# Will this change to a Trainium2 kernel pass its check?

The kernel runs 3 model parts in a row (retnet, hunyuan, clip) on the 8 cores of one Trainium2 chip. It is written with Tile and Bass and kept as a source tree under src/, which a build step joins into one file. The check builds it, runs it in the instruction-level simulator with the race detector on, and compares the outputs with a reference. The source before the change passes.

## The change

~~~diff
--- a/src/hunyuan/layer.py
+++ b/src/hunyuan/layer.py
@@ -77,11 +77,12 @@
     exchanged_tiles(L)
 def project(L):
     L.heads_block = open_block(L, [L.m2, L.xown, L.Kall, L.Vall, *L.mixg], "mod2 xown keys values mix0 mix1")
-    for tt in range(NT):
-        L.before.store(tt)
     L.wm2, plan_m2 = plan_wmod(L, "w_mod2", 22 * 128, 11 * 128)
     L.wo, plan_o = plan_square(L, "w_o", rows="(p t) n -> p t n")
-    L.stream.prefetch("text", [plan_m2, plan_text(L), plan_late_vectors(L) + plan_o])
+    L.stream.prefetch("text", [plan_m2, plan_text(L), plan_late_vectors(L)])
+    for tt in range(4, NT):
+        L.before.store(tt)
+    L.stream.prefetch("w_o", [plan_o])
     text_tiles(L)
     run(L, ORDER_QKV, STEPS)
 def attention(L):
--- a/src/retnet/layer.py
+++ b/src/retnet/layer.py
@@ -52,6 +52,9 @@
     L.y = L.take("own_rows", "y", [P, NB, CW], BF)
     L.handover = Handover(L, "handover.first", NB, CW)
     L.handover.open([f"rows{b}" for b in range(NB)] + names, also)
+def store_rows(L, blocks):
+    for b in blocks:
+        L.handover.store(b)
 def hold_bulk(L):
     L.stream.hold(L.recv.values())
 def settle(L):
--- a/src/schedule.py
+++ b/src/schedule.py
@@ -16,6 +16,7 @@
     modulation_tiles(H)
     retnet.open_handover(R, ["mod01"], [H.m01])
     hunyuan.take_rows(H, R.handover, R.y)
+    retnet.store_rows(R, range(4))
     layers = {"r": (R, retnet.STEPS), "h": (H, hunyuan.STEPS)}
     weave(BETWEEN, layers)
     hunyuan.projection_tiles(H)
~~~

## Review

The diff moves the first four block stores of the handover out of project in src/hunyuan/layer.py into src/schedule.py, right after take_rows. What stands around that call in src/schedule.py, and what do the lines before and after it weave or open?

~~~text
$ cat -n src/schedule.py | sed -n '1,60p'
1	from src.clip import layer as clip
2	from src.common.order import weave
3	from src.hunyuan import layer as hunyuan
4	from src.hunyuan.plan import modulation_tiles
5	from src.retnet import layer as retnet
6	BETWEEN = """
7	h:begin0 r:U2 h:zero0 r:D1 h:vec0 r:t2 r:S0 r:U3 h:cond0 h:zero1 r:D2 r:t3 r:S1 h:zero2 r:U4 h:mod0
8	h:stats0 r:D3 h:apply0 r:t4 r:S2 h:stats1 r:U5 h:tables0 h:finish0 r:D4 h:apply1 r:t5 r:S3 h:stats2 r:D5
9	"""
10	LAST_ROWS = "h:turn0 r:S4 h:bias0 h:qkv0 h:apply2 r:S5 h:norm0 h:stats3 h:apply3"
11	def first_layer(R, H):
12	    retnet.start(R)
13	    retnet.attention(R)
14	    retnet.feed_forward(R)
15	    hunyuan.first_weights(H)
16	    modulation_tiles(H)
17	    retnet.open_handover(R, ["mod01"], [H.m01])
18	    hunyuan.take_rows(H, R.handover, R.y)
19	    layers = {"r": (R, retnet.STEPS), "h": (H, hunyuan.STEPS)}
20	    weave(BETWEEN, layers)
21	    hunyuan.projection_tiles(H)
22	    weave(LAST_ROWS, layers)
23	    retnet.hold_bulk(R)
24	def second_layer(R, H, C):
25	    hunyuan.project(H)
26	    retnet.settle(R)
27	    hunyuan.attention(H)
28	    hunyuan.output(H)
29	    hunyuan.cross(H)
30	    hunyuan.second_norm(H)
31	    clip.prefetch(C)
32	    hunyuan.up(H)
33	    clip.prepare(C)
34	def third_layer(H, C):
35	    clip.both_layers(C, hunyuan.down(H), H.handover)
~~~

The four stores now stand at line 19 before weave, which runs the retnet steps S0 to S5 only later, so a store may precede the production of y. Where is the class Handover, with its open and store, and who else calls them or names its members?

~~~text
$ grep -rnE 'andover|\.before\b' src
src/retnet/layer.py:2:from src.common.handover import Handover
src/retnet/layer.py:51:def open_handover(L, names, also):
src/retnet/layer.py:53:    L.handover = Handover(L, "handover.first", NB, CW)
src/retnet/layer.py:54:    L.handover.open([f"rows{b}" for b in range(NB)] + names, also)
src/retnet/layer.py:58:    L.handover.all_sent()
src/retnet/ffn.py:58:    L.handover.send(b, y, slice(0, CW), f"rows{b}")
src/hunyuan/layer.py:2:from src.common.handover import Handover
src/hunyuan/layer.py:58:    "mod": lambda L, _: modulate(L, L.wm01, [slice(t, D, KT) for t in range(KT)], L.before.block, L.m01, "mod01"),
src/hunyuan/layer.py:72:def take_rows(L, handover, y):
src/hunyuan/layer.py:73:    L.x, L.y, L.before = [handover.rows(tt, D) for tt in range(NT)], y, handover
src/hunyuan/layer.py:81:        L.before.store(tt)
src/hunyuan/layer.py:124:    L.handover = Handover(L, "handover.second", NT, SL)
src/hunyuan/layer.py:125:    L.down_block = L.handover.open([f"{n}{tt}" for n in ("recv", "rows") for tt in range(NT)], also=L.recv)
src/hunyuan/layer.py:135:    L.handover.all_sent()
src/hunyuan/ffn.py:81:    L.handover.send(tt, o[:], slice(0, SL), f"rows{tt}")
src/schedule.py:17:    retnet.open_handover(R, ["mod01"], [H.m01])
src/schedule.py:18:    hunyuan.take_rows(H, R.handover, R.y)
src/schedule.py:35:    clip.both_layers(C, hunyuan.down(H), H.handover)
src/common/handover.py:5:class Handover:
src/common/memory.py:22:188256  24576  handover.first        retnet.down       hunyuan.qkv
src/common/memory.py:23:113632  16896  handover.second       hunyuan.down      clip.start
src/clip/layer.py:67:def both_layers(L, before, handover):
src/clip/layer.py:68:    L.rows = handover.rows
src/clip/layer.py:70:    first = [("before", before), ("stores", handover.stores()), ("rows", normalise_rows(L)), ("open", open_up(L))]
~~~

The grep put the class at src/common/handover.py:5, the single-block store call at src/hunyuan/layer.py:81 and the send for block b at src/retnet/ffn.py:58. What does store read and write, on which engine is it issued, and what does it wait for?

~~~text
$ cat -n src/common/handover.py | sed -n '1,60p'
1	from src.common.exchange import open_block
2	from src.common.names import BF, CORES, P
3	from src.common.planner import Cost
4	from src.common.tiles import rows
5	class Handover:
6	    def __init__(self, L, area, tiles, cols):
7	        self.L, self.sources = L, []
8	        self.landed = [L.take(area, f"rows{b}", [P, CORES, cols], BF) for b in range(tiles)]
9	    def open(self, names, also=()):
10	        self.block = open_block(self.L, [*also, *self.landed], [*names, "sent"])
11	        return self.block
12	    def send(self, b, src, cols, name):
13	        self.block.share(self.landed[b][:, :, cols], src, name, sent="sent")
14	        self.sources.append(src)
15	    def all_sent(self):
16	        self.block.all_sent("sent", len(self.sources), self.sources)
17	    def rows(self, b, n):
18	        return rows(self.landed[b][:])[:, 0:n]
19	    def store(self, b):
20	        sp = self.L.nc.sync
21	        out = self.L.out[b * P:(b + 1) * P, :].rearrange("t (c d) -> t c d", c=CORES)
22	        sp.dma_start(out=out, in_=self.landed[b][:], cond=self.L.m.index(sp) == 0)
23	    def stores(self):
24	        for b, _ in enumerate(self.landed):
25	            yield Cost(("dma", 0.1), needs=[("landed", b)])
26	            self.store(b)
~~~

The same grep showed open_handover at src/retnet/layer.py:51 and all_sent at line 58. What do STEPS hold for U, D, t and S, and what do hold_bulk and settle do in relation to the handover?

~~~text
$ cat -n src/retnet/layer.py | sed -n '1,70p'
1	from src.common.exchange import open_block
2	from src.common.handover import Handover
3	from src.common.names import BF, P
4	from src.common.order import chain, run
5	from src.retnet.config import CW, EARLY, NB, ORDER_ATTN, ORDER_FFN, ORDER_LAST_MIX
6	from src.retnet.ffn import (
7	    down_part, finish, gelu, out_proj, residual, second_rms, send_x1, turn_hid, up_proj,
8	)
9	from src.retnet.loads import load_weights
10	from src.retnet.plan import attention_tiles, ffn_tiles, start_tiles
11	from src.retnet.project import evac_g, evac_v, g_proj, qk_quarter, rope, v_proj
12	from src.retnet.retention import fade_scores, norm_gate, norm_stats, scores, send_mix, share_mix, turn_mix, values
13	from src.retnet.start import startup
14	from src.retnet.stats import hold_pool, later_factors, row_stats, setup_fade, setup_tables
15	STEPS = {
16	    "f": later_factors, "W": load_weights,
17	    **{f"q{q}": qk_quarter(n) for n, q in enumerate("abcd")}, "qk": chain(*map(qk_quarter, range(4))),
18	    "v": v_proj, "g": g_proj,
19	    "rope": rope, "V": evac_v, "G": evac_g, "s": scores, "fade": fade_scores, "pv": values,
20	    "ln": norm_stats, "gate": norm_gate, "M": send_mix, "T": turn_mix, "m": share_mix, "o": out_proj, "r": residual,
21	    "O": chain(out_proj, residual), "X": send_x1, "U": chain(second_rms, up_proj, gelu),
22	    "t": turn_hid, "D": down_part, "S": finish,
23	}
24	def start(L):
25	    start_tiles(L)
26	    setup_tables(L)
27	    startup(L)
28	    hold_pool(L, 0)
29	    block = open_block(L, [L.xall], "x")
30	    hold_pool(L, 1)
31	    block.share(L.xall[:], L.xown[:], "x")
32	    L.sent_xt = block.trigger
33	    row_stats(L)
34	    setup_fade(L)
35	def attention(L):
36	    attention_tiles(L)
37	    names = [f"mix{b}" for b in L.mr] + [f"x1_{b}" for b in L.x1r]
38	    L.mix_block = open_block(L, [*L.mr.values(), *L.x1r.values()], names)
39	    run(L, ORDER_ATTN, STEPS)
40	    L.stream.hold([L.gaT, L.cols])
41	    run(L, ORDER_LAST_MIX, STEPS)
42	    L.stream.hold([L.mr[b] for b in range(NB // 2)])
43	def feed_forward(L):
44	    ffn_tiles(L)
45	    later = [b for b in L.x1r if b not in EARLY]
46	    names = [f"x1_{b}" for b in later] + [f"part{b}" for b in L.recv]
47	    L.ffn_block = open_block(L, [*(L.x1r[b] for b in later), *L.recv.values()], names)
48	    share_mix(L, NB - 1)
49	    run(L, ORDER_FFN, STEPS)
50	    L.stream.hold([*(L.mr[b] for b in range(NB // 2, NB)), *L.x1r.values()])
51	def open_handover(L, names, also):
52	    L.y = L.take("own_rows", "y", [P, NB, CW], BF)
53	    L.handover = Handover(L, "handover.first", NB, CW)
54	    L.handover.open([f"rows{b}" for b in range(NB)] + names, also)
55	def hold_bulk(L):
56	    L.stream.hold(L.recv.values())
57	def settle(L):
58	    L.handover.all_sent()
~~~

Handover.store at src/common/handover.py:19-22 issues an SP DMA from landed[b] and states no wait; the S step is finish, issued in weave. How do open_block and share in src/common/exchange.py (imported at line 1) order a reader of landed against remote writes that arrive, and does that ordering depend on program order?

~~~text
$ cat -n src/common/exchange.py | sed -n '1,80p'
1	from contextlib import ExitStack
2	from src.common.names import CHIP
3	from src.common.tiles import rows, slots
4	RING, STREAMS = 36, 4
5	class Exchange:
6	    def __init__(self, m):
7	        self.m, self.scope, self.opened = m, ExitStack(), 0
8	        m.stack.push(self.scope)
9	    def open(self, landing, names, **how):
10	        self.scope.close()
11	        how = dict(stream=f"turn{self.opened % STREAMS}" if self.opened else "first") | how
12	        cc = self.scope.enter_context(self.m.tc.collective(
13	            replica_groups=CHIP, sems=len(names) if self.opened else RING, shared_outs=[t[:] for t in landing], **how))
14	        self.opened += 1
15	        return Block(self.m, cc, names)
16	def open_block(L, landing, names, **how):
17	    return L.m.exchange.open(landing, names.split() if isinstance(names, str) else names, **how)
18	class Block:
19	    def __init__(self, m, cc, names):
20	        self.m, self.cc = m, cc
21	        self.slots = dict(zip(names, list(cc.sems)[-len(names):]))
22	    def share(self, dst, src, name, **how):
23	        self.send(slots(dst), rows(src), name, repeat="R p f -> S p R f", **how)
24	    def send(self, dst, src, name, sent=None, alone=False, **how):
25	        slot, local = self.slots[name], self.slots.get(sent)
26	        inc = self.cc.remote_dma_broadcast_einops(dst, src, remote_sem=slot, local_sem=local, **how)
27	        self.cc.wait_inc(slot, inc, acquire=[dst], block_collective=alone)
28	        self.trigger = self.cc.last_trigger
29	    def all_sent(self, sent, n, sources):
30	        inc = self.m.nc.gpsimd.remote_dma_broadcast_local_sem_inc
31	        self.cc.wait_inc(
32	            self.slots[sent], n * inc, acquire_for_writing=[t[:] for t in sources], block_collective=True)
~~~

The retnet steps at src/retnet/layer.py:15-23 map S to finish, D to down_part and t to turn_hid. For src/retnet/ffn.py, imported there at line 6: where does finish send the rows, on which engines, and which waits precede the send?

~~~text
$ cat -n src/retnet/ffn.py | sed -n '22,66p'
22	        in1=spread(L.gmT, P), op=ALU.mult,
23	    )
24	    (L.mix_block if b in EARLY else L.ffn_block).share(L.x1r[b][:], L.x1s[b][:], f"x1_{b}")
25	def second_rms(L, b):
26	    ss, mse = L.rings["ss2"].next(), L.rings["mse2"].next()
27	    L.nc.vector.reduce_sum(out=ss[:], in_=L.x1r[b][:, :, NJ * P:].bitcast(F32).rearrange("p c o -> p (c o)"), axis=AXX)
28	    mean_square(L, mse[:], ss[:])
29	    L.rs2[b] = L.rings["rs2"].next()
30	    pow_half(L, L.rs2[b][:], mse[:])
31	def up_proj(L, b):
32	    L.u_ps[b] = summed(L, "u", [P, DV], [
33	        (L.x1r[b][:, c, j * P:(j + 1) * P].bitcast(BF), L.wup[:, c, j, :]) for c in range(CORES) for j in range(NJ)])
34	def gelu(L, b):
35	    L.hid[b] = L.rings["hid"].next()
36	    L.nc.scalar.activation(L.hid[b][:], L.u_ps[b][:], ACTF.Gelu_apprx_tanh, scale=L.rs2[b][:])
37	def turn_hid(L, b):
38	    L.hidT[b] = L.rings["hidT"].next()
39	    turn_strided(L, L.bank("hidT", [P, NE, P], BF), L.hid[b], NE, L.hidT[b])
40	def down_part(L, b):
41	    part = L.rings["part"].next()
42	    for c0 in range(0, D, DV):
43	        cols = slice(c0, c0 + DV)
44	        ps = summed(L, "d", [P, DV], [(L.hidT[b][:, j, :], L.wdn[j][:, cols]) for j in range(NE)])
45	        L.nc.scalar.copy(part[:, cols], ps[:])
46	    L.ffn_block.send(L.recv[b][:], part[:], f"part{b}", rearrange="R p (S n) -> S p R n", sizes={"n": CW})
47	def finish(L, b):
48	    add, r, y = L.nc.vector.tensor_tensor, L.recv[b], L.y[:, b, :]
49	    if b < SUM_ON_PE:
50	        t = L.sums4
51	        add(out=t[:], in0=r[:, 0:4, :], in1=r[:, 4:8, :], op=ALU.add)
52	        add(out=t[:, 0:2, :], in0=t[:, 0:2, :], in1=t[:, 2:4, :], op=ALU.add)
53	        add(out=t[:, 0, :], in0=t[:, 0, :], in1=t[:, 1, :], op=ALU.add)
54	        total = t[:, 0, :]
55	    else:
56	        total = summed(L, "sum", [P, CW], [(L.ident[:], r[:, c, :]) for c in range(CORES)])[:]
57	    add(out=y, in0=total, in1=L.x1[b][:], op=ALU.add)
58	    L.handover.send(b, y, slice(0, CW), f"rows{b}")
~~~

src/retnet/ffn.py:57-58 writes y on Vector and sends block b inside step finish, and src/common/exchange.py:27 attaches the wait with acquire=[dst]. Moved stores at src/schedule.py:19 are thus issued before every send reached through weave. Where does the library define collective, shared_outs, wait_inc and acquire?

~~~text
$ grep -rnE 'shared_outs|def wait_inc|acquire_for_writing' lib/concourse
(library or docs, not printed)
~~~

Open hazards: the moved DMA reads landed[0] to landed[3] before arrival (bad read or race), and memory shared with earlier tenants of handover.first at src/common/memory.py:22. How do the docs describe shared outputs, uninitialised reads, and races of remote writes?

~~~text
$ grep -rnE 'shared_outs|ninitiali[sz]ed|unwritten|remote (write|DMA).*race|race detector' docs
(library or docs, not printed)
~~~

The lib grep pointed to lib/concourse/tile.py:692 and 727-801 for the collective and wait_inc; docs/trainium-docs/programming-models/02-tile.md:87 says that the signal permitting peers' writes must list the tile, for instance through shared_outs. Does wait_inc order an earlier local read of its acquire list, and what state does an opened shared output have before any arrival?

~~~text
$ cat -n lib/concourse/tile.py | sed -n '727,806p'
(library or docs, not printed)
~~~

Which places in lib/ name reads of uninitialised, released or overwritten tiles, so that the diagnostic can be told from a race?

~~~text
$ grep -rnE '[Uu]ninit|stale read|never written|[Uu]nwritten|poison' lib/concourse
(library or docs, not printed)
~~~

The grep of src showed src/common/memory.py:22 giving handover.first a place and a lifetime from retnet.down to hunyuan.qkv. Which other areas overlap bytes 188256 to 212832, that is 188256 plus 24576, and when do they end or start?

~~~text
$ cat -n src/common/memory.py | sed -n '1,60p'
1	STAGES = (
2	    "retnet.start retnet.attention retnet.ffn retnet.down "
3	    "hunyuan.qkv hunyuan.attention hunyuan.query hunyuan.cross hunyuan.up hunyuan.down clip.start clip.layers"
4	).split()
5	END = 212832
6	PLAN = """
7	0       256    ident                 retnet.start      clip.layers
8	
9	256     9632   retnet.keep           retnet.start      retnet.down
10	9888    24672  retnet.xts            retnet.start      retnet.down
11	34560   56320  retnet.proj           retnet.start      retnet.attention
12	34560   36864  retnet.ffn            retnet.ffn        retnet.down
13	71424   16512  retnet.x1             retnet.ffn        retnet.down
14	90880   20480  retnet.right          retnet.start      retnet.attention
15	105216  6144   retnet.hid            retnet.ffn        retnet.down
16	111360  7840   retnet.small          retnet.start      retnet.down
17	119200  11328  retnet.early          retnet.start      retnet.ffn
18	130528  32768  retnet.weights        retnet.start      retnet.ffn
19	163296  49152  retnet.landing        retnet.start      retnet.ffn
20	
21	143200  3072   own_rows              retnet.down       hunyuan.qkv
22	188256  24576  handover.first        retnet.down       hunyuan.qkv
23	113632  16896  handover.second       hunyuan.down      clip.start
24	
25	256     33728  hunyuan.heads         hunyuan.qkv       hunyuan.cross
26	33984   384    hunyuan.rstd          hunyuan.cross     hunyuan.up
27	34560   13824  hunyuan.text          hunyuan.qkv       hunyuan.attention
28	34560   11072  hunyuan.own           hunyuan.query     hunyuan.up
29	45632   2112   hunyuan.x2tok         hunyuan.query     hunyuan.down
30	48384   30976  hunyuan.w_o           hunyuan.qkv       hunyuan.query
31	48384   16896  hunyuan.w_up          hunyuan.cross     hunyuan.up
32	65280   8448   hunyuan.part          hunyuan.up        hunyuan.down
33	79360   8448   hunyuan.residual      hunyuan.query     hunyuan.up
34	88992   8288   hunyuan.qkv           retnet.down       hunyuan.attention
35	97280   6688   hunyuan.bias_rows     retnet.down       hunyuan.qkv
36	97280   15936  hunyuan.scores        hunyuan.attention hunyuan.attention
37	88992   17856  hunyuan.cross         hunyuan.query     hunyuan.cross
38	88992   5632   hunyuan.down          hunyuan.up        hunyuan.down
39	208736  2112   hunyuan.o             hunyuan.down      hunyuan.down
40	96160   2112   hunyuan.xb            hunyuan.up        hunyuan.up
41	106848  4608   hunyuan.up            hunyuan.up        hunyuan.up
42	113632  5632   hunyuan.w_mod2        hunyuan.qkv       hunyuan.qkv
43	119264  11264  hunyuan.norm          retnet.down       hunyuan.qkv
44	113632  16896  hunyuan.gathered      hunyuan.query     hunyuan.up
45	130528  12672  hunyuan.keep          retnet.down       hunyuan.down
46	146400  16896  hunyuan.hT            hunyuan.qkv       hunyuan.qkv
47	163296  11616  hunyuan.w_qkv         retnet.down       hunyuan.qkv
48	143200  30976  hunyuan.w_co          hunyuan.attention hunyuan.cross
49	174880  2112   hunyuan.mixT          hunyuan.query     hunyuan.query
50	143200  16896  hunyuan.recv          hunyuan.down      hunyuan.down
51	174912  11264  hunyuan.w_mod01       retnet.down       hunyuan.qkv
52	176992  30976  hunyuan.w_cq          hunyuan.attention hunyuan.query
53	176992  16896  hunyuan.w_mod345      hunyuan.cross     hunyuan.cross
54	193888  5632   hunyuan.gate          hunyuan.cross     hunyuan.up
55	208736  2112   hunyuan.x1b           hunyuan.query     hunyuan.query
56	176992  16896  hunyuan.w_down        hunyuan.up        hunyuan.down
57	199520  9216   hunyuan.hid           hunyuan.up        hunyuan.down
58	
59	256     20480  clip.w_qkv            hunyuan.up        clip.layers
60	20736   2560   clip.masks            hunyuan.up        clip.layers
~~~

lib/concourse/tile.py:739-741 says of buffers that the peers wrote and that acquire= names: what the core reads or writes there afterwards waits for the arrivals; it states no such wait for earlier stores. src/common/memory.py:19 and 22 put retnet.landing over all but the last 384 of the handover bytes until retnet.ffn. lib/concourse/timeline_sim.py:176 names a check of uninitialised reads. Is a read of a tile with no writer, or of another tensor's bytes, raised at build or in simulation?

~~~text
$ grep -rnE '(before (it is|being|any|it was) writ|no writer|not (been )?written|without (a|any) (prior )?write|another tensor|[Uu]ninitiali[sz]ed (read|SBUF|mem)|ReadBefore|StaleRead|reads? (of )?(unwritten|uninit))' lib/concourse
(library or docs, not printed)
~~~

The last grep did not show a build refusal. It pointed to lib/concourse/bass_interp_rust.pyi:462, where a comment describes a read check, on by default, that raises for bytes unwritten or belonging to another tensor. Still open are whether the build refuses first and whether the race detector reports first. Does the check on the changed kernel stop at the moved stores with a bad read?

## Verdict

1. The change traces store(0) to store(3) after take_rows (src/schedule.py:18) and before weave(BETWEEN).
2. Handover.store (src/common/handover.py:19-22) reads landed[b] by an SP DMA on the core with index 0 and states no wait.
3. Those rows are produced later: finish, step S (src/retnet/layer.py:22), computes y and sends it at src/retnet/ffn.py:57-58. S0 to S3 stand in BETWEEN (src/schedule.py:7-8), after the moved calls.
4. Before the change the stores stood in project, traced after both weaves. Block.send announces arrivals with acquire=[dst] (src/common/exchange.py:27), and wait_inc makes later accesses wait. The moved reads precede that marker, so no arrival wait covers them.
5. Memory: handover.first starts at 188256 (src/common/memory.py:22). Retnet.landing spans 163296 to 212448 (163296 + 49152) until retnet.ffn, line 19. The moved stores likely find old or unwritten bytes. The simulator's read check raises on either.
6. Race: open permits peers' writes, and no line read orders those writes behind the early SP reads. This is open and likely a real second fault, but the read likely runs well before the first arrival.
7. Stores 4 and later still follow the weave that holds S4 and S5. The SP order against the w_o prefetch and the lifetime end at hunyuan.qkv were not followed and stay open, with less weight.
8. A refusal at build is open too. The heaviest risk is the read before arrival, which comes out as a bad read.

Forecast: bad read.

## The check

~~~text
tile_stack_retnet_hunyuan_clip.py: 49 modules, 2855 lines
E   concourse.bass_interp.WorkerFailure: Worker process crashed during simulation: 1 (exit code 1)
E   Worker 1 raised RuntimeError: Attempt to read data for sbuf tensor rows0_259_1802 (id: 206) accessed memory that's potentially conflicting with
E     - mr3_46_619 (debug: Some(OpDebugInfo(OpDebugInfoData { op_name: None, tensorizer_id: None, filename: Some("tile_stack_retnet_hunyuan_clip.py"), lineno: Some(269), bass_funcname: Some("common_arena__Arena.place"), kernel_name: Some("test_tile_stack_retnet_hunyuan_clip:timed_kernel"), 
E    [len(self.mem_ids) = 790]
E   caused by RuntimeError: in instruction I-1811: OpDebugInfo(OpDebugInfoData { op_name: None, tensorizer_id: None, filename: Some("tile_stack_retnet_hunyuan_clip.py"), lineno: Some(1741), bass_funcname: Some("common_handover__Handover.store"), kernel_name: Some("test_tile_stack_retnet_hunyuan_clip:timed_kernel"), 
1 failed
~~~

## Finding the cause

The check did stop with a bad read: instruction I-1811 in Handover.store read rows0 over bytes of mr3. A later place for the stores must follow S0 to S3. Which DMA or prefetch calls on the SP engine (nc.sync) stand near projection_tiles, so that a waiting store ahead of them can be weighed?

~~~text
$ grep -rnE 'def projection_tiles|nc\.sync|\.prefetch\(|\.hold\(|def weave|def run' src
src/retnet/layer.py:40:    L.stream.hold([L.gaT, L.cols])
src/retnet/layer.py:42:    L.stream.hold([L.mr[b] for b in range(NB // 2)])
src/retnet/layer.py:50:    L.stream.hold([*(L.mr[b] for b in range(NB // 2, NB)), *L.x1r.values()])
src/retnet/layer.py:59:    L.stream.hold(L.recv.values())
src/retnet/start.py:21:        for engine in (L.nc.sync, L.nc.scalar):
src/hunyuan/layer.py:35:    L.stream.prefetch("first", [plan_m01, plan_wqkv(L)])
src/hunyuan/layer.py:74:def projection_tiles(L):
src/hunyuan/layer.py:82:    L.stream.prefetch("text", [plan_m2, plan_text(L), plan_late_vectors(L)])
src/hunyuan/layer.py:85:    L.stream.prefetch("w_o", [plan_o])
src/hunyuan/layer.py:93:    L.stream.prefetch("cross", [plan_cq, plan_co[:4], L.gate, plan_co[4:]])
src/schedule.py:32:    clip.prefetch(C)
src/common/handover.py:20:        sp = self.L.nc.sync
src/common/stream.py:18:        self.queues = {"bulk": nc.sync, "small": nc.scalar, "own": nc.gpsimd}
src/common/stream.py:53:            self.hold([arrived])
src/common/order.py:2:def run(L, order, steps):
src/common/order.py:6:def weave(order, layers):
src/common/planner.py:20:    def run(self, start, cost):
src/common/planner.py:57:    def run(self, strands):
src/clip/output.py:32:        engine = nc.scalar if ch is not CHUNKS[0] and b % 2 else nc.sync
src/clip/start.py:26:    die = L.m.index(L.nc.sync) // GROUP
src/clip/loads.py:12:    L.stream.prefetch("first", [load(name) for name in ("w_k", "w_v", "w_q")])
~~~

The earlier grep put take_rows at src/hunyuan/layer.py:72 and the remaining stores in project. What does project issue before and after its stores in the changed tree?

~~~text
$ cat -n src/hunyuan/layer.py | sed -n '28,100p'
28	COLS = [slice(128 * j, 128 * j + 128) for j in range(33)]
29	def begin(L, _):
30	    constants(L)
31	    norm_tiles(L)
32	    head_tiles(L)
33	def first_weights(L):
34	    L.wm01, plan_m01 = plan_wmod(L, "w_mod01", 0, 22 * 128, pieces=2)
35	    L.stream.prefetch("first", [plan_m01, plan_wqkv(L)])
36	def modulate(L, pieces, cols, block, every, name):
37	    part = L.keep("part_" + name, [P, every.shape[2]])
38	    mod_matvec(L, pieces, cols, part[:])
39	    block.share(every[:], part[:], name)
40	def finish_first(L, _):
41	    turn_early_vectors(L)
42	    L.mod01 = L.keep("mod01", [P, 22])
43	    mod_finish(L, L.m01[:], L.mod01[:], L.b01[:])
44	def finish_mod(L, every, a, b):
45	    mod_finish(L, every, L.modT[:, a * KT:b * KT], L.vec["b_mod"][:, a * KT:b * KT])
46	def output_bias(L):
47	    L.nc.vector.tensor_tensor(L.x1T[:], L.x1T[:], spread(L.vec["b_co"], OWN), ALU.add)
48	def late_loads(L):
49	    L.wm345, plan_m345 = plan_wmod(L, "w_mod345", 33 * 128, 33 * 128)
50	    L.stream.later("wm345", plan_m345 + plan_up(L), L.Vall)
51	def ffn_gate(L):
52	    finish_mod(L, L.m345[:, :, 2 * KT:3 * KT], 3, 4)
53	    split_gate(L)
54	STEPS = {
55	    "begin": begin, "zero": clear_heads,
56	    "vec": lambda L, _: L.stream.load(plan_cond(L) + bias_rows(L) + head_rows(L)), "cond": lambda L, _: silu_cond(L),
57	    "tables": lambda L, _: L.nc.scalar.preload_act_table_set("natural_log_exp_and_others"),
58	    "mod": lambda L, _: modulate(L, L.wm01, [slice(t, D, KT) for t in range(KT)], L.before.block, L.m01, "mod01"),
59	    "finish": finish_first, "stats": ln_stats, "apply": ln_apply,
60	    "turn": turn_tiles, "bias": lambda L, _: spread_qkv_bias(L), "qkv": qkv_matmul, "norm": qkv_norm, "heads": turn_head_vectors,
61	    "own": share_own_rows,
62	    "modo": lambda L: modulate(L, L.wm2, COLS[0:KT], L.heads_block, L.m2, "mod2"), "qk": qk_turn, "max": early_max,
63	    "E": exp_scores, "V": weigh_values, "M": maxima, "S": last_max, "R": max_row, "X": send_mix,
64	    "warm": lambda L, n: L.warm(n), "text": text_turn,
65	    "kv": text_kv, "kn": text_norm, "vecs": turn_vectors, "gateo": lambda L: finish_mod(L, L.m2[:], 0, 1),
66	    "base": residual_base, "mix": turn_mix, "gain": text_gain, "share": text_share,
67	    "open": lambda L: L.stream.open_gate(L.gate, L.Vall, L.nc.gpsimd), "o": o_group,
68	    "cq": cq_group, "bco": output_bias, "cn": cq_norm, "cs": cross_scores, "ct": cross_turn, "late": late_loads,
69	    "cv": cross_values, "tx": turn_mix2, "co": co_part, "gatef": ffn_gate,
70	    "modx": lambda L: modulate(L, L.wm345, COLS, L.cross_block, L.m345, "mod345"),
71	}
72	def take_rows(L, handover, y):
73	    L.x, L.y, L.before = [handover.rows(tt, D) for tt in range(NT)], y, handover
74	def projection_tiles(L):
75	    qkv_tiles(L)
76	    attention_tiles(L)
77	    exchanged_tiles(L)
78	def project(L):
79	    L.heads_block = open_block(L, [L.m2, L.xown, L.Kall, L.Vall, *L.mixg], "mod2 xown keys values mix0 mix1")
80	    L.wm2, plan_m2 = plan_wmod(L, "w_mod2", 22 * 128, 11 * 128)
81	    L.wo, plan_o = plan_square(L, "w_o", rows="(p t) n -> p t n")
82	    L.stream.prefetch("text", [plan_m2, plan_text(L), plan_late_vectors(L)])
83	    for tt in range(4, NT):
84	        L.before.store(tt)
85	    L.stream.prefetch("w_o", [plan_o])
86	    text_tiles(L)
87	    run(L, ORDER_QKV, STEPS)
88	def attention(L):
89	    run(L, ORDER_HEADS, STEPS)
90	    L.gate = L.stream.gate("heads_arrived")
91	    L.wcq, plan_cq = plan_square(L, "w_cq")
92	    L.wco, plan_co = plan_square(L, "w_co")
93	    L.stream.prefetch("cross", [plan_cq, plan_co[:4], L.gate, plan_co[4:]])
94	    L.nc.scalar.preload_act_table_set("natural_log_exp_and_others")
95	def output(L):
96	    residual_tiles(L)
97	    run(L, ORDER_OUTPUT, STEPS)
98	def cross(L):
99	    own_tiles(L)
100	    L.cross_block = open_block(L, [L.m345, *L.cAll, L.rall, L.x2tok], "first0 first1 second rstd x2tok mod345")
~~~

src/schedule.py imports weave from src/common/order.py (its line 2). Does weave trace the named steps strictly in the printed order, so that S3 is traced before weave(BETWEEN) returns?

~~~text
$ cat -n src/common/order.py | sed -n '1,50p'
1	from src.common.names import DATA
2	def run(L, order, steps):
3	    for word in order.split():
4	        name = word.rstrip("0123456789")
5	        steps[name](L, *map(int, word[len(name):]))
6	def weave(order, layers):
7	    for word in order.split():
8	        name, step = word.split(":")
9	        L, steps = layers[name]
10	        run(L, step, steps)
11	def chain(*steps):
12	    def all_of_them(L, *digits):
13	        for step in steps:
14	            step(L, *digits)
15	    return all_of_them
16	def scoped(fn):
17	    def step(L, *args, **kw):
18	        tag = fn.__name__ + "_".join(str(a) for a in args if isinstance(a, (int, str)))
19	        with L.nc.named_scope(tag):
20	            return fn(L, *args, **kw)
21	    return step
22	def after(m, later, earlier, reason="loads go between the exchanges"):
23	    m.tc.add_manual_dep(later.ins, earlier.ins.name, DATA, reason=reason)
24	def beside(m, later, earlier, reason="other quadrants of the PSUM bank"):
25	    m.tc.declare_no_dep(later.ins, earlier.ins, reason=reason)
26	def seen_by(engine, tiles):
27	    return engine.keepalive_nop([engine.lower_ap(t[:]) for t in tiles])
~~~

weave runs the steps in printed order (src/common/order.py:6-10), so S3 is traced once weave(BETWEEN) returns. S0 to S3 all stand there. The diff also splits one prefetch in two around the later stores. What do prefetch, hold and the queues in src/common/stream.py assume about order on SP?

~~~text
$ cat -n src/common/stream.py | sed -n '1,78p'
1	from contextlib import contextmanager
2	from dataclasses import dataclass
3	from src.common.names import BF, P
4	from src.common.order import after as start_after, seen_by
5	RING = 36
6	@dataclass
7	class Load:
8	    out: object
9	    src: object
10	    queue: str = "bulk"
11	    tile: object = None
12	    behind: object = None
13	class Stream:
14	    def __init__(self, m):
15	        self.m, nc = m, m.nc
16	        self.ring = [m.tc.alloc_semaphore(f"load{i}") for i in range(RING)]
17	        self.turn, self.flight = 0, []
18	        self.queues = {"bulk": nc.sync, "small": nc.scalar, "own": nc.gpsimd}
19	    @contextmanager
20	    def section(self, name, groups, done):
21	        loads = {n: group for n, group in groups.items() if isinstance(group, list)}
22	        assert len(loads) <= RING
23	        sems = {n: self.ring[(self.turn + i) % RING] for i, n in enumerate(loads)}
24	        self.turn += len(loads)
25	        for n, group in loads.items():
26	            tiles = {id(load.tile): load.tile for load in group if load.tile is not None}
27	            done[sems[n], 16 * len(group)] = list(tiles.values())
28	        with self.m.nc.named_scope("load_" + name), self.m.tc.tile_critical(name=name, done=done):
29	            for n, group in groups.items():
30	                if n not in loads:
31	                    self.queues["bulk"].wait_ge(group, 1)
32	                    continue
33	                for load in group:
34	                    queue, src = self.queues[load.queue], load.src() if callable(load.src) else load.src
35	                    if load.behind:
36	                        queue.wait_ge(sems[load.behind], 16 * len(loads[load.behind]))
37	                    queue.dma_start(out=load.out, in_=src).then_inc(sems[n], 16)
38	            yield sems
39	    def prefetch(self, name, plan):
40	        with self.section("load_" + name, dict(enumerate(plan)), {}):
41	            pass
42	    def load(self, loads, after=None, depth=None):
43	        for load in loads:
44	            one = self.queues[load.queue].dma_start(out=load.out, in_=load.src)
45	            if after is not None:
46	                start_after(self.m, one, after)
47	            if depth and len(self.flight) >= depth:
48	                start_after(self.m, one, self.flight[-depth], reason="limit the weight loads in flight")
49	            if depth:
50	                self.flight.append(one)
51	    def later(self, name, loads, arrived):
52	        with self.m.nc.named_scope("load_" + name):
53	            self.hold([arrived])
54	            self.load(loads)
55	    def hold(self, tiles):
56	        seen_by(self.queues["bulk"], tiles)
57	    def gate(self, name):
58	        return self.m.tc.alloc_semaphore(name)
59	    def open_gate(self, gate, tile, engine):
60	        seen_by(engine, [tile]).then_inc(gate, 1)
61	class Tiled:
62	    def __init__(self, L, area, n, cols, per):
63	        self.per = per
64	        cuts = [(k0, min(per, n - k0)) for k0 in range(0, n, per)]
65	        self.chunks = [(k0, k, L.at(area, area, [P, k, cols], BF, 2 * cols * k0)) for k0, k in cuts]
66	    def row(self, kt):
67	        return self.chunks[kt // self.per][2][:, kt % self.per, :]
68	    def loads(self, src):
69	        return [Load(t[:], src[:, k0:k0 + k, :], tile=t) for k0, k, t in self.chunks]
~~~

The names text and w_o are given to the two prefetch calls at src/hunyuan/layer.py:82 and 85. Where else do those names or other uses of stream names occur?

~~~text
$ grep -rnE '"text"|"w_o"|stream\.(later|gate|open_gate|load|window)' src
src/retnet/config.py:13:        "w_q": cols, "w_k": cols, "w_v": cols, "w_g": cols, "w_o": cols, "w_up": cols, "w_down": (ALL_AXES, None),
src/retnet/loads.py:37:    L.stream.load([
src/retnet/loads.py:38:        Load(L.wo[:], L.ins["w_o"].rearrange("(h p j) n -> p h j n", p=P, j=NE)),
src/hunyuan/layer.py:50:    L.stream.later("wm345", plan_m345 + plan_up(L), L.Vall)
src/hunyuan/layer.py:56:    "vec": lambda L, _: L.stream.load(plan_cond(L) + bias_rows(L) + head_rows(L)), "cond": lambda L, _: silu_cond(L),
src/hunyuan/layer.py:64:    "warm": lambda L, n: L.warm(n), "text": text_turn,
src/hunyuan/layer.py:67:    "open": lambda L: L.stream.open_gate(L.gate, L.Vall, L.nc.gpsimd), "o": o_group,
src/hunyuan/layer.py:81:    L.wo, plan_o = plan_square(L, "w_o", rows="(p t) n -> p t n")
src/hunyuan/layer.py:82:    L.stream.prefetch("text", [plan_m2, plan_text(L), plan_late_vectors(L)])
src/hunyuan/layer.py:85:    L.stream.prefetch("w_o", [plan_o])
src/hunyuan/layer.py:90:    L.gate = L.stream.gate("heads_arrived")
src/hunyuan/layer.py:114:    L.stream.later("w_down", plan_down(L), L.rall)
src/hunyuan/text.py:13:    L.memT = L.at("text", "memT", [P, 8, M_TXT], BF, 4096)
src/hunyuan/text.py:15:        tp = L.bank("text", [P, 4, 256], BF)
src/hunyuan/loads.py:26:    L.memx = L.at("text", "memx", [P, 2, D_TXT], BF)
src/hunyuan/loads.py:27:    L.wckv = L.at("text", "wckv", [P, 2, 8, SL], BF, 8192)
src/clip/config.py:53:        "w_o": (None, _TP, None), "w_down": (None, _TP, None),
src/clip/layer.py:54:    L.stream.load(loads)
src/clip/project.py:69:        yield Cost(("pe", mm(n, 3 * count)), join=not at, bank="mm", keep=True, needs=[("w_o", l)], rank=3)
src/clip/project.py:71:            w, part = L.w["w_o", l], partials(L, ch)
src/clip/plan.py:61:    L.nc.gpsimd.memset(L.tile("w_o", "w_o", [P, 3, DIM], BF)[HD:P, 2, :], 0.0)
src/clip/loads.py:43:    ins, load = L.ins, lambda out, src, depth: L.stream.load([Load(out, src)], L.plan.due(), depth)
src/clip/loads.py:54:        yield Cost(("dma", 0.82 / RATE[depth]), needs=used("o", l - 1), sets=("w_o", l), lag=2.0)
src/clip/loads.py:55:        w = L.w["w_o", l] = L.t["w_o"]
src/clip/loads.py:57:            load(w[:, m, :], ins["w_o"][l, m * P:(m + 1) * P, :], depth)
src/clip/loads.py:58:        load(w[0:HD, 2, :], ins["w_o"][l, 256:320, :], depth)
~~~

In src/common/stream.py:35-36 a load with behind waits for another group of the same section, and line 19-27 takes one ring semaphore per group of loads. The split of w_o into its own section thus matters if its loads carry behind. What do the plan functions in src/hunyuan/loads.py give?

~~~text
$ cat -n src/hunyuan/loads.py | sed -n '1,70p'
1	from src.common.names import BF, P
2	from src.common.stream import Load, Tiled
3	from src.common.tiles import row_of
4	from src.common.vectors import Stack
5	from src.hunyuan.config import D, D_TXT, E, HID, HT, KT, SL
6	def plan_cond(L):
7	    L.cond = L.keep("cond", [1, SL], BF)
8	    return [Load(L.cond[:], L.ins["cond"][:, :], "small", L.cond)]
9	def plan_wmod(L, area, c0, n, pieces=1):
10	    m = n // pieces
11	    src, out, plan, late = L.ins["w_mod"], [], [], []
12	    for i in range(pieces):
13	        wa = L.at(area, "wma", [P, m], BF, 4 * i * m)
14	        wb = L.at(area, "wmb", [48, m], BF, 4 * i * m + 2 * m)
15	        cols = slice(c0 + i * m, c0 + i * m + m)
16	        plan.append(Load(wa[:], src[0:128, cols], tile=wa))
17	        late.append(Load(wb[:], src[128:176, cols], tile=wb))
18	        out.append((wa, wb))
19	    return out, plan + late
20	def plan_wqkv(L):
21	    for i in range(3):
22	        L.wqkv[i] = L.take("w_qkv", "wqkv", [P, KT, SL], BF)
23	    return [Load(L.wqkv[i][:], L.ins[n].rearrange("(p t) n -> p t n", t=KT), tile=L.wqkv[i])
24	            for i, n in enumerate(("w_q", "w_k", "w_v"))]
25	def plan_text(L):
26	    L.memx = L.at("text", "memx", [P, 2, D_TXT], BF)
27	    L.wckv = L.at("text", "wckv", [P, 2, 8, SL], BF, 8192)
28	    weights = [Load(L.wckv[:, i, :, :], L.ins[n].rearrange("(p t) n -> p t n", t=8), tile=L.wckv)
29	               for i, n in enumerate(("w_ck", "w_cv"))]
30	    return [Load(L.memx[:], L.ins["mem"].rearrange("(t p) n -> p t n", p=P), tile=L.memx), *weights]
31	def plan_square(L, name, rows="(t p) n -> p t n", per=2):
32	    w = Tiled(L, name, KT, D, per)
33	    return w, w.loads(L.ins[name].rearrange(rows, p=P))
34	def plan_up(L):
35	    L.wup = Tiled(L, "w_up", KT, HID, 3)
36	    return L.wup.loads(L.ins["w_up"].rearrange("(t p) n -> p t n", p=P))
37	def plan_down(L):
38	    L.wdn = Tiled(L, "w_down", HT, D, 2)
39	    return L.wdn.loads(L.ins["w_down"].rearrange("(t p) n -> p t n", p=P))
40	def bias_rows(L):
41	    ins = L.ins
42	    L.bm01r = L.take("bias_rows", "bm01r", [1, 2 * D], BF)
43	    L.bqkvr = L.take("bias_rows", "bqkvr", [1, 3 * SL], BF)
44	    return [Load(L.bm01r[:], row_of(ins["b_mod"][0:2 * D]), "small")] + [
45	        Load(L.bqkvr[:, i * SL:(i + 1) * SL], row_of(ins[n]), "small") for i, n in enumerate(("b_q", "b_k", "b_v"))]
46	def head_rows(L):
47	    ins, heads = L.ins, Stack(L, "keep", "headT", 20, E)
48	    L.heads = heads
49	    return [heads.load(n, row_of(ins[n]), 1, queue="small") for n in ("g_qn", "g_kn", "g_cqn", "g_ckn")] + [
50	        heads.load("b_cq", ins["b_cq"].rearrange("(h e) -> h e", e=E), 16, queue="small")]
51	def plan_late_vectors(L):
52	    ins, vec, loads = L.ins, Stack(L, "keep", "vecT", 83), []
53	    L.vec = vec
54	    for name, lo in (("b_mod", 2 * D), ("b_o", 0), ("b_co", 0), ("b_down", 0), ("b_up", 0)):
55	        n = ins[name].shape[0] // 128 - lo // 128
56	        loads.append(vec.load(name, ins[name][lo:lo + 128 * n].rearrange("(m p) -> m p", p=128), n))
57	    L.bckv = L.keep("bckv", [P, 2 * SL], BF)
58	    return loads + [Load(L.bckv[:, i * SL:(i + 1) * SL], row_of(ins[n]).to_broadcast([P, SL]), tile=L.bckv)
59	                    for i, n in enumerate(("b_ck", "b_cv"))]
~~~

Lines 35-36 of src/common/stream.py use the behind field, and the bulk queue also feeds the stored rows. Which loads set behind or choose a queue?

~~~text
$ grep -rnE 'behind|queue=|"small"|"own"' src
src/retnet/start.py:30:            ("ev", at["own"], [L.cols]), ("ev", at["own", NB - 1], [L.xown]), ("ev", at["rope", 1], L.turn),
src/retnet/start.py:44:        L.nc.scalar.wait_ge(sem["own"], 32)
src/retnet/start.py:74:        for name, count in (("own", 32), ("gm", 16), ("ld", 16)):
src/retnet/start.py:80:        self.fill("own", make, lambda room: L.nc.vector.tensor_copy(out=L.cols[:], in_=out[:, 0, 0:2 * NJ + 1]), 0)
src/retnet/start.py:83:        self.piece(("own", b), [L.xs[:, b, j::NJ] for j in range(NJ)], lambda room: L.nc.vector.tensor_tensor(
src/retnet/start.py:119:            if word == "own":
src/retnet/start.py:138:        self.empty(lambda n: dve, before=lambda n: n == at["own", NB - 1] and dve.wait_ge(self.sem["sq"], squares),
src/retnet/start.py:139:                   after=lambda n: n in (at["ga"], at["own"]) and dve.wait_ge(self.emptied, n))
src/retnet/plan.py:19:    **{n: ("small", [P, 1], F32, 2) for n in ("ve", "negm", "rstd", "shift", "ss2", "mse2", "rs2")},
src/retnet/plan.py:20:    "bn": ("small", [P, 6], F32, 2), "mv": ("small", [P, 2], F32, 2), "x1b": ("small", [P, CW], BF, 2),
src/retnet/plan.py:21:    "x1junk": ("small", [P, CW], BF, 1), "mixT": ("small", [P, NE, P], BF, 4), "x1s": ("small", [P, X1_W], U16, 3),
src/retnet/loads.py:21:        "ga": lambda: Load(L.ga8[:], ins["g_a"].rearrange("(c x) -> c x", c=CORES), "small"),
src/retnet/loads.py:22:        "gm": lambda: Load(L.own[:, CW:n], row_of(ins["g_m"][:]), "small"),
src/retnet/loads.py:23:        "ld": lambda: Load(L.own[:, n:n + 1], row_of(ins["log_decay"][:]), "small"),
src/retnet/loads.py:29:    return {n: [_first(L, n)] for n in f"{LOADS_BULK} {LOADS_SMALL}".split()} | {"own": [
src/retnet/loads.py:30:        Load(L.xs[:], lambda: L.ins["x"][:, cols()].rearrange("(b t) d -> t b d", t=P), "own", behind=XS_AFTER),
src/retnet/loads.py:31:        Load(L.own[:, 0:CW], lambda: row_of(L.ins["g_a"][cols()]), "own"),
src/hunyuan/layer.py:61:    "own": share_own_rows,
src/hunyuan/plan.py:60:    L.qc = L.take("own", "qc", [E, H, OWN], BF)
src/hunyuan/plan.py:61:    L.cT = L.take("own", "cT", [P, 2, KT, HALF], BF)
src/hunyuan/plan.py:62:    L.x2rows = L.take("own", "x2rows", [OWN, D], BF)
src/hunyuan/plan.py:63:    L.rall = L.take("own", "rall", [P, 8, OWN])
src/hunyuan/loads.py:8:    return [Load(L.cond[:], L.ins["cond"][:, :], "small", L.cond)]
src/hunyuan/loads.py:44:    return [Load(L.bm01r[:], row_of(ins["b_mod"][0:2 * D]), "small")] + [
src/hunyuan/loads.py:45:        Load(L.bqkvr[:, i * SL:(i + 1) * SL], row_of(ins[n]), "small") for i, n in enumerate(("b_q", "b_k", "b_v"))]
src/hunyuan/loads.py:49:    return [heads.load(n, row_of(ins[n]), 1, queue="small") for n in ("g_qn", "g_kn", "g_cqn", "g_ckn")] + [
src/hunyuan/loads.py:50:        heads.load("b_cq", ins["b_cq"].rearrange("(h e) -> h e", e=E), 16, queue="small")]
src/common/stream.py:12:    behind: object = None
src/common/stream.py:18:        self.queues = {"bulk": nc.sync, "small": nc.scalar, "own": nc.gpsimd}
src/common/stream.py:35:                    if load.behind:
src/common/stream.py:36:                        queue.wait_ge(sems[load.behind], 16 * len(loads[load.behind]))
src/common/vectors.py:8:    def load(self, name, src, rows, at=None, cols=slice(None), queue="bulk"):
src/clip/layer.py:52:    for table, queue in ((1, "small"), (0, "own"), (2, "own")):
src/clip/start.py:31:    L.t["ones"] = filled(dve, tile("small", "ones", [P, P], BF), 1.0)
src/clip/start.py:32:    L.neghalf = filled(dve, tile("small", "neghalf", [P, 1], F32), -0.5)
src/clip/start.py:33:    table = filled(dve, tile("small", "picks", [P, 3, HD], BF), 0.0)
src/clip/start.py:41:        L.own_pick[n, i] = tile("small", f"own{n}_{i}", [P, own], BF)
src/clip/start.py:87:    return [Load(raw[:, i, :], L.ins[n][0].rearrange("(p m) -> p m", m=MT), "small") for i, n in enumerate(("g_a", "b_a"))]
src/clip/start.py:89:    L.nc.vector.tensor_copy(L.tile("small", "first_cols", [P, 2, MT], F32)[:], L.t["first_raw"][:])
src/clip/loads.py:20:            loads.append(stack.load(name, L.ins[name][:, :].rearrange("l (m p) -> (l m) p", p=P), 2 * MT, at, queue=queue))
(45 lines in all)
~~~

The behind field is set at src/retnet/loads.py:30, outside the w_o plan (src/hunyuan/loads.py:31-33), so the split of the prefetch leaves no wait on a missing group. Whether SP blocks behind a store stays open. Does the check pass with the four stores traced after weave(BETWEEN), when S0 to S3 have announced their rows?

The message names a read of rows0 over bytes of mr3, made on worker 1 by instruction I-1811 in Handover.store. The change put retnet.store_rows(R, range(4)) at src/schedule.py:19, ahead of weave(BETWEEN, layers). weave traces steps in printed order (src/common/order.py:6-10), and S0 to S3 stand in BETWEEN. Each S step is finish, whose send at src/retnet/ffn.py:58 announces the arrival of rows b with acquire=[dst] (src/common/exchange.py:27). That makes later reads and writes of dst wait. The four stores are traced earlier, so nothing makes them wait for rows0 to rows3. The area handover.first begins at 188256 (src/common/memory.py:22), inside retnet.landing, 163296 + 49152 = 212448, so the DMA finds bytes last written through mr3.

~~~diff
--- a/src/schedule.py
+++ b/src/schedule.py
@@ -16,9 +16,9 @@
     modulation_tiles(H)
     retnet.open_handover(R, ["mod01"], [H.m01])
     hunyuan.take_rows(H, R.handover, R.y)
-    retnet.store_rows(R, range(4))
     layers = {"r": (R, retnet.STEPS), "h": (H, hunyuan.STEPS)}
     weave(BETWEEN, layers)
+    retnet.store_rows(R, range(4))
     hunyuan.projection_tiles(H)
     weave(LAST_ROWS, layers)
     retnet.hold_bulk(R)
~~~

The check likely passes. The four stores are traced after the sends of S0 to S3, so each SP DMA waits for its arrival and reads the rows, and they remain ahead of the loads in project. The remaining risk is a wait on SP that holds up a later load.

~~~text
tile_stack_retnet_hunyuan_clip.py: 49 modules, 2855 lines
Relative error of output 0 in the simulator: 4.580e-03
Relative error of output 1 in the simulator: 5.368e-03
Relative error of output 2 in the simulator: 6.748e-03
1 passed
~~~

The fix was run again with one part left out at a time (lines of the changed kernel):
- src/schedule.py:19: needed; without it: E   concourse.bass_interp.WorkerFailure: Worker process crashed during simulation: 1 (exit code 1)
- src/schedule.py:22: needed; without it: E   AssertionError: relative error 8.159380e-01 > 2e-2 in output 0

## Why

The change called retnet.store_rows(R, range(4)) in src/schedule.py before weave(BETWEEN, layers), which holds S0 to S3. Each S step is finish, which sends its block at src/retnet/ffn.py:58; Block.send then names the landing tile in acquire= (src/common/exchange.py:27). Handover.store states no wait of its own, and the early stores, traced before weave(BETWEEN, layers), had no announced arrival to wait for. The run stopped in Handover.store, where the read of rows0 met bytes of mr3. With the same call directly after weave(BETWEEN, layers), and nothing else altered, the check passed. The failing run names rows0 alone, so rows1 to rows3 are not isolated.

In these runs, the store of rows0 failed when traced before the send that announces its arrival, and held when traced after it, in project or directly after weave(BETWEEN, layers).

Read before the verdict: src/schedule.py:1-60, src/common/handover.py:1-60, src/retnet/layer.py:1-70, src/common/exchange.py:1-80, src/retnet/ffn.py:22-66, lib/concourse/tile.py:727-806, src/common/memory.py:1-60.
